# Will this change to a Trainium2 kernel pass its check?

The kernel runs 3 model parts in a row (gemma, jetmoe, whisper) on the 8 cores of one Trainium2 chip. It is written with Tile and Bass and kept as a source tree under src/, which a build step joins into one file. The check builds it, runs it in the instruction-level simulator with the race detector on, and compares the outputs with a reference. The source before the change passes.

## The change

~~~diff
--- a/src/jetmoe/combine.py
+++ b/src/jetmoe/combine.py
@@ -27,11 +27,11 @@
         copy(k.nc, name, k.mine[in_batch(g)[0]][:, cols], k.sums[b][:])
 def hand_on(k, i):
     spread_rows(k.ex, k.x_next, k.mine[i][0 : OWN // TB, :], batch_columns(i))
-def collect(k, i):
+def collect(k, i, b):
     cols, own = batch_columns(i), OWN // TB
-    def pieces(rank):
-        return [(k.y[ts(rank, own), b, cols], k.mine[i][ts(b, own), :]) for b in range(TB)]
-    k.ex_root.root(pieces, [k.y[:]], own=True, wait=False)
+    k.ex_root.root(
+        lambda rank: [(k.y[ts(rank, own), b, cols], k.mine[i][ts(b, own), :])], [k.y[:]], own=True, wait=False
+    )
 def store(k, b):
     for _, rank in k.net.peers.arms([SP]):
         if not rank:
--- a/src/jetmoe/order.py
+++ b/src/jetmoe/order.py
@@ -121,10 +121,9 @@
     with k.tc.If(flag > 0):
         recompute_dense(k)
 def open_root(k):
-    k.ex_root = Exchange(k.net, [k.y[:]], sends=len(BATCHES), lanes=len(BATCHES), stream="root")
-def collect_rows(k):
-    for i in range(len(BATCHES)):
-        collect(k, i)
+    k.ex_root = Exchange(k.net, [k.y[:]], sends=len(BATCHES) * TB, lanes=len(BATCHES), stream="root")
+def collections(k):
+    return [lambda i=i, b=b: collect(k, i, b) for b in range(TB) for i in range(len(BATCHES))]
 def collected(k):
     k.ex_root.root_arrived([k.y[:]])
     return [lambda _, b=b: store(k, b) for b in range(TB)]
--- a/src/schedule.py
+++ b/src/schedule.py
@@ -13,7 +13,6 @@
         jetmoe_to_whisper(j, w)
         whisper.self_attention(w)
         whisper.self_output(w)
-        jetmoe.collect_rows(j)
         whisper.cross_attention(w)
         whisper.cross_mixing(w)
         whisper.cross_output(w, stores=lambda: jetmoe.collected(j))
@@ -53,4 +52,5 @@
     jetmoe.fallback(j)
     whisper.connect(w, jetmoe.handed(j))
     jetmoe.open_root(j)
+    w.drips += jetmoe.collections(j)
 
--- a/src/whisper/order.py
+++ b/src/whisper/order.py
@@ -26,6 +26,10 @@
         super().__init__(program, "whisper", Space(program.arena, "whisper", WHISPER, WHISPER_BANKS))
         self.mark = {}
         self.oT = None
+        self.drips = []
+def drip(k, n=1):
+    for _ in range(min(n, len(k.drips))):
+        k.drips.pop(0)()
 def prepare(k):
     k.remote = remote_tiles(k)
     load_early(k)
@@ -65,6 +69,7 @@
     more_constants(k)
     evacuate_qk(k)
     swap_c(k)
+    drip(k)
     project_qkv(k, 2)
     self_transposes(k)
     run("M0 T21")
@@ -79,6 +84,7 @@
     warm(1, 0)
     self_mix(k, (0, 1))
     gather_mixO(k)
+    drip(k)
     run("T40")
     self_transposes_c(k)
     run("K30")
@@ -89,6 +95,7 @@
     warm(1, 4)
     self_mix(k, (2,))
     gather_mixC(k)
+    drip(k, 2)
 def self_output(k):
     run = k.background.run
     row_tables(k)
@@ -97,6 +104,7 @@
     k.background.settle()
     k.res1 = residual(k, k.xb, 4, 0, "res1")
     o_projection(k, lambda: run("T41 M2"), lambda: run("norms"))
+    drip(k)
     run("K40 T50 T51 K41 K50 K51 M4 v_bias")
     fold_cq(k)
 def value(k, f, load=2):
@@ -109,24 +117,29 @@
     swap_k(k, 0, 4)
     spread_cq(k)
     swap_k(k, 4, 6)
+    drip(k, 2)
     bg.loads += k.stream.one_by_one(late_weights(k))
     run("V00 V01", load=2)
     cross_q(k)
     run("V10 V11", load=2)
     swap_cq(k)
+    drip(k)
     cross_q_tiles(k)
     bg.settle()
     k.kv_banks[:] = KV_BANKS_BESIDE_SCORES
     k.res2 = residual(k, k.x1f, 5, 2, "res2", more=6)
     swap_v(k, 0, 2)
+    drip(k, 2)
     cross_scores(k, 0)
     cross_qc_tile(k)
     cross_softmax(k, 0)
     value(k, 2)
+    drip(k)
     cross_scores(k, 1)
     cross_softmax(k, 1)
     k.nc.scalar.preload_act_table_set("gelu_apprx_tanh_and_others")
     value(k, 3)
+    drip(k)
     value(k, 4, load=0)
     cross_norm(k, 0)
     value(k, 5, load=0)
@@ -148,6 +161,7 @@
     fold_up(k, (0, 1, 2))
     co_projection(k, lambda: warm(2, 3))
     fold_up(k, (3, 4))
+    assert not k.drips
     k.background.loads += stores()
     k.background.load_rest(k.mark["x2s"])
     final_residual(k)
~~~

## Review

The diff splits the root collection into one send per batch and row group, and raises sends in open_root to len(BATCHES) * TB while lanes stays len(BATCHES). Where are Exchange, ex_root, root_arrived, BATCHES and TB defined and used in src/?

~~~text
$ grep -rnE 'class Exchange|Exchange\(|ex_root|root_arrived|BATCHES\b.*=|^TB\b|\bTB =|def root|OWN =|lanes' src
src/jetmoe/config.py:3:TB = T // P
src/jetmoe/config.py:13:OWN = T // N_CORES
src/jetmoe/config.py:29:BATCHES = ((0,), (1,), (2, 3))
src/jetmoe/config.py:30:DOWN = (
src/jetmoe/order.py:76:    k.ex = Exchange(k.net, remote, sends=3 + len(BATCHES) + 2, lanes=len(BATCHES) + 1)
src/jetmoe/order.py:124:    k.ex_root = Exchange(k.net, [k.y[:]], sends=len(BATCHES), lanes=len(BATCHES), stream="root")
src/jetmoe/order.py:129:    k.ex_root.root_arrived([k.y[:]])
src/jetmoe/combine.py:34:    k.ex_root.root(pieces, [k.y[:]], own=True, wait=False)
src/whisper/order.py:43:    k.ex = Exchange(k.net, [tile[:] for tile in k.remote], sends=20, lanes=1, tally=True)
src/gemma/order.py:28:    k.ex = Exchange(k.net, [tile[:] for tile in early], sends=24, lanes=6, stream="early")
src/gemma/order.py:116:    k.ex_hid = Exchange(k.net, [tile[:] for tile in k.hid.values()], sends=12, lanes=5, stream="hid")
src/gemma/order.py:147:    k.ex_out = Exchange(k.net, [tile[:] for tile in (*k.y_all, k.rows["z"], k.zg_all)], sends=9, lanes=9, stream="out")
src/common/exchange.py:14:class Exchange:
src/common/exchange.py:15:    def __init__(self, net, buffers, sends, lanes, stream=None, tally=False):
src/common/exchange.py:17:        self.block = net.block(buffers, sends + lanes, stream)
src/common/exchange.py:19:        slots = list(self.cc.sems)[-(sends + lanes) :]
src/common/exchange.py:20:        self.arrivals, self.lanes, self.tally = slots[:sends], slots[sends:], tally
src/common/exchange.py:27:        lane = self.lanes.pop(0)
src/common/exchange.py:28:        self.lanes.append(lane)
src/common/exchange.py:76:    def root(self, pieces, buffers, lane=True, own=False, wait=True):
src/common/exchange.py:93:    def root_arrived(self, buffers):
~~~

The grep placed the Exchange class in src/common/exchange.py from line 14, with root at 76 and root_arrived at 93; lanes are popped and appended at 27 and 28, so they rotate. What do the lane reuse, the arrival counts and the waits look like when sends exceed lanes?

~~~text
$ cat -n src/common/exchange.py | sed -n '1,80p'
1	import concourse.bass as bass
2	from concourse.kernels.custom_comms import collective
3	from src.common.base import ALL, ALU
4	from src.common.peers import Peers
5	RING = 51
6	EVERY_ENGINE = 16
7	class Net:
8	    def __init__(self, tc):
9	        self.tc, self.nc, self.peers, self.opened = tc, tc.nc, Peers(tc), 0
10	    def block(self, buffers, slots, stream):
11	        n = slots if self.opened else RING
12	        self.opened += 1
13	        return self.tc.collective(replica_groups=ALL, shared_outs=list(buffers), sems=n, stream=stream)
14	class Exchange:
15	    def __init__(self, net, buffers, sends, lanes, stream=None, tally=False):
16	        self.tc, self.nc, self.peers = net.tc, net.nc, net.peers
17	        self.block = net.block(buffers, sends + lanes, stream)
18	        self.cc = self.block.__enter__()
19	        slots = list(self.cc.sems)[-(sends + lanes) :]
20	        self.arrivals, self.lanes, self.tally = slots[:sends], slots[sends:], tally
21	        self.unread = []
22	        self.to_root = []
23	        self.at_root = []
24	    def _lane(self, wanted=True):
25	        if not wanted:
26	            return None
27	        lane = self.lanes.pop(0)
28	        self.lanes.append(lane)
29	        while not self.tally and any(u[0] is lane for u in self.unread):
30	            self._settle_oldest()
31	        return lane
32	    def _close(self):
33	        if self.block is not None:
34	            self.block.__exit__(None, None, None)
35	            self.block = None
36	    def _sent(self, lane, count, sources):
37	        self._close()
38	        if lane is not None:
39	            self.unread.append((lane, count, sources))
40	    @property
41	    def last_send(self):
42	        return self.cc.last_trigger
43	    def everyone(self, dst, src, announce=True, lane=True, **pattern):
44	        arrived, lane = self.arrivals.pop(0), self._lane(lane)
45	        how = {} if lane is None else {"local_sem": lane}
46	        inc = self.cc.remote_dma_broadcast_einops(dst, src, remote_sem=arrived, **how, **pattern)
47	        self._sent(lane, self.nc.gpsimd.remote_dma_broadcast_local_sem_inc, [src])
48	        if announce:
49	            self.announce((arrived, inc, [dst]))
50	        return arrived, inc, [dst]
51	    def scatter(self, dst, src, pattern, **how):
52	        return self.everyone(dst, src, rearrange=pattern, **how)
53	    def gather(self, dst, src):
54	        free = " ".join("abcd"[: len(src.shape) - 1])
55	        return self.everyone(dst, src, repeat=f"R p {free} -> S p R {free}")
56	    def announce(self, arrival):
57	        sem, inc, buffers = arrival
58	        self.cc.wait_inc(sem, inc, acquire=buffers)
59	    def _transfer(self, to, mask, pieces, arrived):
60	        pieces = [([src], [bass.Dst(dst, rid=to.rid, pnc=to.pnc, write_sem=arrived.sem)]) for dst, src in pieces]
61	        return bass.RemoteDMATransfer(dma_engine_mask=mask, pieces=pieces, alu_op=bass.HOSTGEN_ALU_COPY)
62	    def pair(self, moves):
63	        arrived, lane = self.arrivals.pop(0), self._lane()
64	        share = EVERY_ENGINE // len(moves(0))
65	        for arm, rank in self.peers.arms():
66	            transfers = []
67	            for n, (flip, pieces) in enumerate(moves(rank % 2)):
68	                to, mask = self.peers.reach(arm, rank ^ flip)
69	                mine = sum(1 << e for e in range(n * share, (n + 1) * share))
70	                assert mask & mine == mine, (arm.logical, mask)
71	                transfers.append(self._transfer(to, mine, pieces, arrived))
72	            self.cc.remote_dma_fused(transfers, local_sem=lane)
73	        every = [piece for parity in range(2) for _, pieces in moves(parity) for piece in pieces]
74	        self._sent(lane, EVERY_ENGINE, [src for _, src in every])
75	        self.announce((arrived, EVERY_ENGINE, [dst for dst, _ in every]))
76	    def root(self, pieces, buffers, lane=True, own=False, wait=True):
77	        arrived, lane = self.arrivals.pop(0), self._lane(lane)
78	        if lane is not None:
79	            self.to_root.append((lane, [src for _, src in pieces(0)]))
80	        for arm, rank in self.peers.arms():
~~~

Exchange rotates lanes at lines 24 to 31, and the guard at 29 looks into self.unread, whereas root appends to self.to_root at 79, so lane reuse by root is possibly unguarded. How does root send, count and wait after line 80, and does root_arrived match the new count of sends?

~~~text
$ cat -n src/common/exchange.py | sed -n '76,140p'
76	    def root(self, pieces, buffers, lane=True, own=False, wait=True):
77	        arrived, lane = self.arrivals.pop(0), self._lane(lane)
78	        if lane is not None:
79	            self.to_root.append((lane, [src for _, src in pieces(0)]))
80	        for arm, rank in self.peers.arms():
81	            to, mask = self.peers.reach(arm, 0)
82	            if rank or own:
83	                how = {} if lane is None else {"local_sem": lane}
84	                self.cc.remote_dma_fused([self._transfer(to, mask, pieces(rank), arrived)], **how)
85	            if not rank and wait:
86	                self._wait_at_root(arrived, own, mask, buffers)
87	        self._close()
88	        if not wait:
89	            self.at_root.append((arrived, own))
90	    def _wait_at_root(self, arrived, own, mask, buffers):
91	        increments = self.peers.root_increments + own * mask.bit_count()
92	        self.cc.wait_inc(arrived, increments, acquire=list(buffers))
93	    def root_arrived(self, buffers):
94	        for arm, rank in self.peers.arms():
95	            mask = self.peers.reach(arm, 0)[1]
96	            for (read, sources), (_, own) in zip(self.to_root, self.at_root):
97	                if rank or own:
98	                    self.cc.wait_inc(read, mask.bit_count(), acquire_for_writing=sources, block_collective=True)
99	            for arrived, own in () if rank else self.at_root:
100	                self._wait_at_root(arrived, own, mask, buffers)
101	        self.at_root, self.to_root = [], []
102	    def _settle_oldest(self):
103	        lane, count, sources = self.unread.pop(0)
104	        self.cc.wait_inc(lane, count, acquire_for_writing=sources, block_collective=True)
105	    def release(self, tile):
106	        while any(src.tensor.name == tile[:].tensor.name for u in self.unread for src in u[2]):
107	            self._settle_oldest()
108	    def settle(self):
109	        if self.tally and self.unread:
110	            sources = [src for u in self.unread for src in u[2]]
111	            self.unread = [(self.unread[0][0], sum(u[1] for u in self.unread), sources)]
112	        while self.unread:
113	            self._settle_oldest()
114	def sum_over_cores(tc, part, total):
115	    collective(tc, "AllReduce", ALU.add, ALL, ins=[part], outs=[total])
116	def gather_over_cores(tc, part, every):
117	    collective(tc, "AllGather", ALU.bypass, ALL, ins=[part], outs=[every])
~~~

Line 97 to 98 showed one wait per recorded send on its lane, each for mask.bit_count(), and root never fills self.unread, so line 29 never settles a lane for it. How does the library treat wait_inc and remote_dma_fused local_sem when one semaphore has several increments outstanding?

~~~text
$ grep -rnE 'def wait_inc|def remote_dma_fused|class RemoteDMATransfer|block_collective|def collective\(|last_trigger|SemaphoreRace|semaphore race|sem.*race' lib/concourse
(library or docs, not printed)
~~~

The exchange lines leave the lane counts open while T, P, TB and the drips decide how many sends fall on a lane. What value does T have, and which lines touch k.mine, k.y and the calls around collected?

~~~text
$ grep -rnE '^(T|P|N_CORES|D|H)(,| =)|\bT, |\.mine\b|k\.y\b|k\.y =|collect|open_root|\bhanded\b' src
src/jetmoe/config.py:2:T = 512
src/jetmoe/config.py:4:D = 2048
src/jetmoe/fallback.py:11:from src.jetmoe.config import batch_columns, CAP, D, E, EPS, N_BANKS, ND, NF, OWN, T, TB, WIN
src/jetmoe/fallback.py:43:        self.mine = tile("hid", "mine", [P, E], F32)
src/jetmoe/fallback.py:48:    own, every = k.nc.dram_tensor("dense_own", [OWN, D], BF16), k.nc.dram_tensor("dense_x", [T, D], BF16)
src/jetmoe/fallback.py:56:    dve.tensor_tensor(s.mine[:], s.gates[:], k.is_mine[:], ALU.mult)
src/jetmoe/fallback.py:57:    dve.tensor_reduce(s.weight[:], s.mine[:], AX.X, ALU.add)
src/jetmoe/fallback.py:93:    part = nc.dram_tensor("dense_part", [T, D], F32)
src/jetmoe/fallback.py:94:    total = nc.dram_tensor("dense_total", [T, D], F32)
src/jetmoe/fallback.py:117:    for i, mine in enumerate(k.mine):
src/jetmoe/order.py:8:from src.jetmoe.combine import collect, copy_sums, finish_sums, hand_on, send_rows, start_sums, store
src/jetmoe/order.py:36:def receive(k, handed):
src/jetmoe/order.py:37:    k.x = handed.columns(D)
src/jetmoe/order.py:123:def open_root(k):
src/jetmoe/order.py:124:    k.ex_root = Exchange(k.net, [k.y[:]], sends=len(BATCHES), lanes=len(BATCHES), stream="root")
src/jetmoe/order.py:125:def collect_rows(k):
src/jetmoe/order.py:127:        collect(k, i)
src/jetmoe/order.py:128:def collected(k):
src/jetmoe/order.py:129:    k.ex_root.root_arrived([k.y[:]])
src/jetmoe/order.py:131:def handed(k):
src/jetmoe/plan.py:31:    k.mine = [
src/jetmoe/combine.py:27:        copy(k.nc, name, k.mine[in_batch(g)[0]][:, cols], k.sums[b][:])
src/jetmoe/combine.py:29:    spread_rows(k.ex, k.x_next, k.mine[i][0 : OWN // TB, :], batch_columns(i))
src/jetmoe/combine.py:30:def collect(k, i):
src/jetmoe/combine.py:33:        return [(k.y[ts(rank, own), b, cols], k.mine[i][ts(b, own), :]) for b in range(TB)]
src/jetmoe/combine.py:34:    k.ex_root.root(pieces, [k.y[:]], own=True, wait=False)
src/jetmoe/combine.py:38:            k.stream.store([(k.out[ts(b, P), :], k.y[:, b, :])])
src/whisper/cross_attn.py:6:from src.whisper.config import HF, NA, NB, SCALE, T, TC
src/whisper/config.py:2:T = 96
src/whisper/config.py:3:D = 1280
src/whisper/mlp.py:19:    pt = k.bank("x2_turned", [T, 2, 80])
src/whisper/mlp.py:21:    k.res3 = k.tile("work", "res3", [T, CW], F32)
src/whisper/mlp.py:28:    dg = k.tile("work", "ln3_dg", [T, 2, 2, T])
src/whisper/mlp.py:31:    bc_ps, ident = [], k.const.ident[:T, :T]
src/whisper/mlp.py:36:        bc_ps.append(spread_diagonals(k, "ln3", [dg[:, c, n, :] for n in range(2)], k.const.ones[:T, :]))
src/whisper/mlp.py:54:    st = k.tile("work", "ln3_tot", [T, 4], F32)
src/whisper/mlp.py:58:    rstd = k.tile("work", "ln3_rstd", [T, 1], F32)[:]
src/whisper/mlp.py:106:    ps = k.bank("reduce", [T, CW])
src/whisper/mlp.py:109:    k.yc = k.tile("work", "yc", [T, CW])
src/whisper/order.py:51:def connect(k, handed):
(90 lines in all)
~~~

TB divides T = 512, and the drips send each batch once per b, so three lanes are reused in turn while waits stay at root_arrived. The grep pointed to lib/concourse/tile.py lines 727 to 806 for wait_inc. Does one wait take a running target or a clearing count?

~~~text
$ cat -n lib/concourse/tile.py | sed -n '727,806p'
(library or docs, not printed)
~~~

Lines 727 to 806 showed a declared gain per wait, executed on Pool when block_collective is set; whether it is a running target was not shown. The new root block takes 15 slots instead of 6 (12 plus 3), so slots of a neighbour may shift. In which order are the blocks opened, and what lies between open_root and collected?

~~~text
$ cat -n src/schedule.py | sed -n '1,60p'
1	from src.common.steps import run
2	from src.gemma import order as gemma
3	from src.jetmoe import order as jetmoe
4	from src.whisper import order as whisper
5	def run_layers(program):
6	    with program.tc.manual_schedule():
7	        g, j, w = gemma.Gemma(program), jetmoe.Jetmoe(program), whisper.Whisper(program)
8	        gemma.attention(g)
9	        gemma.first_group(g)
10	        gemma_to_jetmoe(g, j)
11	        jetmoe.before_routed(j)
12	        jetmoe.routed(j)
13	        jetmoe_to_whisper(j, w)
14	        whisper.self_attention(w)
15	        whisper.self_output(w)
16	        jetmoe.collect_rows(j)
17	        whisper.cross_attention(w)
18	        whisper.cross_mixing(w)
19	        whisper.cross_output(w, stores=lambda: jetmoe.collected(j))
20	def gemma_to_jetmoe(g, j):
21	    mlp, tail = gemma.other_groups(g), gemma.output(g, first=jetmoe.D)
22	    run(mlp, 1)
23	    jetmoe.begin(j)
24	    run(mlp)
25	    run(tail, 1)
26	    jetmoe.prefetch(j, after=g.hidden_sent)
27	    jetmoe.receive(j, gemma.handed(g))
28	    for t in range(3):
29	        run(tail, 1)
30	        if t == 0:
31	            jetmoe.load_routed(j, 1)
32	        jetmoe.route(j, t)
33	    gemma.store(g, 0)
34	    gemma.store(g, 1)
35	    run(tail, 1)
36	    jetmoe.tile_ahead(j, 0, between=lambda: run(tail, 1))
37	    jetmoe.tile_ahead(j, 1)
38	    run(tail, 1)
39	    jetmoe.load_routed(j, 2, after=g.last_finished)
40	    jetmoe.last_tiles(j)
41	    run(tail)
42	    jetmoe.connect(j)
43	    gemma.store(g, 2)
44	    gemma.store(g, 3)
45	    jetmoe.load_routed(j, 3)
46	def jetmoe_to_whisper(j, w):
47	    head, tail = whisper.prepare(w), jetmoe.combine(j)
48	    run(head, 1)
49	    run(tail, 1)
50	    head.send(j.rows_sent)
51	    run(tail)
52	    run(head)
53	    jetmoe.fallback(j)
54	    whisper.connect(w, jetmoe.handed(j))
55	    jetmoe.open_root(j)
~~~

The drips run between sends, so the slots that Tile hands out and the rule for one semaphore with several sends decide the result. Where does the library hand out slots in ring order, refuse a slot in two hands, and turn remote_wait_inc gains into targets?

~~~text
$ grep -rnE '_refuse_a_slot_in_two_hands|_token_that_waits_out|def remote_wait_inc|collective_wait_slots|next_slot|_slot_ring|cumulative|running (total|count)|local_sem.*(several|earlier|same slot|more than)|ring of|in turn' lib/concourse/tile.py
(library or docs, not printed)
~~~

Schedule lines 53 to 55 open root after whisper.connect; the ring is documented in lib/concourse/tile.py near 2337, its target rule was not shown. The first hazard is that each lane collects four sends awaited piecewise. What do the docs say of several outstanding sends on one semaphore and of the semaphore race?

~~~text
$ grep -rnE '[Ss]emaphore ?[Rr]ace|local_sem|in flight.*semaphore|semaphore.*in flight|intermediate (value|count)|partial (count|sum)|different increments' docs
(library or docs, not printed)
~~~

The grep pointed to 05-dma-engines.md line 152: with two transfers in flight on one semaphore, a lower target can be met before the earlier one has landed. Each root lane now has TB sends and TB separate waits, which is that shape. What does remote_dma_fused, pointed to at lib/concourse/tile.py line 1141, say about local_sem reuse?

~~~text
$ cat -n lib/concourse/tile.py | sed -n '1141,1215p'
(library or docs, not printed)
~~~

The guard at exchange lines 29 and 30 never sees root's lanes, so no wait separates two sends of one lane; the library rule is still open. The earlier grep pointed to lib/concourse/race_detector.pyi line 42 for SemaphoreRace. Does the detector name a wait that other increments can meet?

~~~text
$ cat -n lib/concourse/race_detector.pyi | sed -n '1,80p'
(library or docs, not printed)
~~~

The stub lists the class SemaphoreRace without its rule, and remote_dma_fused sends local_sem to the class text. The grep pointed to tile.py lines 604 to 655 for the collective class, where a wait on everything sent on a slot is named. Does that text allow several sends on a slot with separate waits?

~~~text
$ cat -n lib/concourse/tile.py | sed -n '626,705p'
(library or docs, not printed)
~~~

The class text does not settle the case: its warning at lines 653 and 654 concerns sends that follow a wait which Pool does not execute, whereas the waits of root_arrived are executed and come after all the root sends. Slot placement and the REBASE order stay open. Does the check report the lane reuse as a semaphore race?

## Verdict

1. The change splits each batch's root send into TB sends, with sends=len(BATCHES)*TB and lanes=len(BATCHES). T = 512; BATCHES has three entries.
2. Arrivals: exchange.py:77 pops a fresh arrival slot per send, and lines 99-100 wait on each, so arrival counts do not mix.
3. Lanes: before, three sends used three lanes, one increment set per lane. Now lines 27-28 rotate the three lanes, and each carries TB sends, one for each b.
4. Guard: line 29 settles a lane only if self.unread holds it. root appends to self.to_root (line 79), never calling _sent, so no wait separates two sends on a lane.
5. root_arrived (lines 96-98) then waits once per send for mask.bit_count(). The first wait on a lane can be met by a mix of engine increments from several sends. The DMA page at line 152 describes this kind of mix-up for two DMAs in flight on one semaphore. settle sums the counts of a tally exchange into one wait; root_arrived does not.
6. Drips: the hunks request 1+1+2+1+2+1+2+1+1 sends, likely emptying the list before the assertion.
7. Open: slot overlap after the block grows from 6 to 15, Pool order against other streams, REBASE placement, and the lifetime of k.mine and k.y; none was closed by lines read.
8. The lane reuse weighs most: the race detector likely reports a semaphore race.

Forecast: semaphore race.

## The check

~~~text
tile_stack_gemma_jetmoe_whisper.py: 50 modules, 3088 lines
E   concourse.bass_interp.WorkerRaceCondition: Worker process crashed during simulation: 2 (exit code 1), 3 (exit code 1), 4 (exit code 1), 5 (exit code 1), 6 (exit code 1), 7 (exit code 1), 8 (exit code 1)
E   Worker 2 raised bass_rust.SemaphoreRace: Pool (I-11953) waits for semaphore $133 collective_32_88 >= 48, which can be met by Pool (I-8490) (incremented it to 48) and also by Pool (I-10668) (incremented it to 96): on hardware the wait may pass after either.
E   (The other workers' errors are in this exception's `raised`, and on stderr.)
1 failed
~~~

## Finding the cause

The answer held: Worker 2 raised SemaphoreRace on semaphore $133 of collective_32_88, a wait for 48 that increments to 48 and to 96 both meet. It remains to tie it to a lane. Which lines of check.log name I-11953, I-8490, I-10668 or the semaphore, and with which source lines?

~~~text
$ grep -rnE 'I-11953|I-8490|I-10668|exchange\.py|combine\.py|SemaphoreRace|I-[0-9]+\) waits' check.log
30:bass_rust.SemaphoreRace: Pool (I-11893) waits for semaphore $133 collective_32_88 >= 40, which can be met by Pool (I-8486) (incremented it to 40) and also by Pool (I-10664) (incremented it to 64): on hardware the wait may pass after either.
44:bass_rust.SemaphoreRace: Pool (I-11905) waits for semaphore $133 collective_32_88 >= 40, which can be met by Pool (I-8487) (incremented it to 40) and also by Pool (I-10665) (incremented it to 64): on hardware the wait may pass after either.
58:bass_rust.SemaphoreRace: Pool (I-11953) waits for semaphore $133 collective_32_88 >= 48, which can be met by Pool (I-8490) (incremented it to 48) and also by Pool (I-10668) (incremented it to 96): on hardware the wait may pass after either.
72:bass_rust.SemaphoreRace: Pool (I-11917) waits for semaphore $133 collective_32_88 >= 40, which can be met by Pool (I-8488) (incremented it to 40) and also by Pool (I-10666) (incremented it to 64): on hardware the wait may pass after either.
86:bass_rust.SemaphoreRace: Pool (I-11965) waits for semaphore $133 collective_32_88 >= 48, which can be met by Pool (I-8491) (incremented it to 48) and also by Pool (I-10669) (incremented it to 96): on hardware the wait may pass after either.
100:bass_rust.SemaphoreRace: Pool (I-11881) waits for semaphore $133 collective_32_88 >= 40, which can be met by Pool (I-8485) (incremented it to 40) and also by Pool (I-10663) (incremented it to 64): on hardware the wait may pass after either.
114:bass_rust.SemaphoreRace: Pool (I-11977) waits for semaphore $133 collective_32_88 >= 48, which can be met by Pool (I-8492) (incremented it to 48) and also by Pool (I-10670) (incremented it to 96): on hardware the wait may pass after either.
129:E   Worker 2 raised bass_rust.SemaphoreRace: Pool (I-11953) waits for semaphore $133 collective_32_88 >= 48, which can be met by Pool (I-8490) (incremented it to 48) and also by Pool (I-10668) (incremented it to 96): on hardware the wait may pass after either.
~~~

All seven messages name $133: waits for 40 with rivals at 40 and 64, or for 48 with rivals at 48 and 96. With four sends of 8 or 16 each, 32 + 4*8 = 64 and 32 + 4*16 = 96, likely the steps. Does the log tell the source line of the waiting instruction or of the trigger?

~~~text
$ cat -n check.log | sed -n '1,60p'
1	INFO:   [tile-dce] test_tile_stack_gemma_jetmoe_whisper: removed unused tile 'gemma_y_mine3' (IR name 'gemma_y_mine3_3478', tag 'offset=161472 bytes=576 bufs=1 align_bytes=32_sbuf_95', space SB): no instruction reads or writes it
2	INFO:   [tile-sched] seeded slot tags at schedule_block entry: 425
3	INFO: coresim phase load the stock activation tables: 0.72s wall, 0.44s cpu in this process
4	INFO: coresim shared blob: 0.11GiB/core x 8 cores = 0.86GiB (poisoned at alloc) less 0.30GiB of inputs used in place; top mems: jetmoe_w_up=0.01GiB, jetmoe_w_gate=0.01GiB, jetmoe_w_down=0.01GiB, gemma_w_up=0.00GiB, gemma_w_gate=0.00GiB, gemma_w_down=0.00GiB, dense_total=0.00GiB, dense_part=0.00GiB; the run needs 0.6GiB (extra 0.0GiB), 0.6GiB fits
5	INFO: coresim phase allocate and poison shared mems (171 mems): 0.23s wall, 1.49s cpu in this process
6	INFO: forking 8 workers as a tree
7	Worker: 1, cores: [0]
8	Worker: 2, cores: [1]
9	Worker: 3, cores: [2]
10	Worker: 4, cores: [3]
11	Worker: 5, cores: [4]
12	Worker: 6, cores: [5]
13	Worker: 7, cores: [6]
14	Worker: 8, cores: [7]
15	INFO: coresim phase fork 8 workers: 0.14s wall, 0.11s cpu in this process
16	INFO: coresim phase copy 0.2 GB of inputs into 8 cores (0.3 GB used in place): 0.06s wall, 0.12s cpu in this process
17	Worker 8 failed:
30	bass_rust.SemaphoreRace: Pool (I-11893) waits for semaphore $133 collective_32_88 >= 40, which can be met by Pool (I-8486) (incremented it to 40) and also by Pool (I-10664) (incremented it to 64): on hardware the wait may pass after either.
31	Worker 5 failed:
44	bass_rust.SemaphoreRace: Pool (I-11905) waits for semaphore $133 collective_32_88 >= 40, which can be met by Pool (I-8487) (incremented it to 40) and also by Pool (I-10665) (incremented it to 64): on hardware the wait may pass after either.
45	Worker 2 failed:
58	bass_rust.SemaphoreRace: Pool (I-11953) waits for semaphore $133 collective_32_88 >= 48, which can be met by Pool (I-8490) (incremented it to 48) and also by Pool (I-10668) (incremented it to 96): on hardware the wait may pass after either.
59	Worker 6 failed:
~~~

The size of each step depends on the engine mask of an arm, which root_arrived counts with bit_count. Which lines of src/common/peers.py define reach, the masks and root_increments?

~~~text
$ grep -rnE . src/common/peers.py
1:from concourse.libnrt import ArmIdentity
2:from concourse.replica_groups import get_dma_mask_from_physical
3:from src.common.base import N_CORES, POOL
4:ARMS = 128
5:class Peers:
6:    def __init__(self, tc):
7:        self.tc = tc
8:        self.cores = [ArmIdentity(i, n=ARMS) for i in range(ARMS)]
9:        self.by_logical = {core.logical: core for core in self.cores}
10:        sums = {
11:            sum(self.reach(self.by_logical[chip + r], 0)[1].bit_count() for r in range(1, N_CORES))
12:            for chip in range(0, ARMS, N_CORES)
13:        }
14:        (self.root_increments,) = sums
15:    def arms(self, engines=(POOL,)):
16:        for arm in self.tc.SwitchCoreId(list(engines), n=ARMS):
17:            yield arm, arm.logical % N_CORES
18:    def registers(self, engine, queue, values):
19:        nc = self.tc.nc
20:        regs = {name: nc.alloc_register(engine=engine, name="core_" + name) for name in values}
21:        for _, rank in self.arms([engine]):
22:            for name, value in values.items():
23:                queue.reg_mov(regs[name], value(rank))
24:        most = {name: max(value(r) for r in range(N_CORES)) for name, value in values.items()}
25:        return {
26:            name: nc.snap(reg, engines=[engine], donate=True, min_val=0, max_val=most[name])
27:            for name, reg in regs.items()
28:        }
29:    def reach(self, arm, rank):
30:        to = self.by_logical[arm.logical - arm.logical % N_CORES + rank].pa
31:        return to, get_dma_mask_from_physical(arm.pa.phys, to.phys)
~~~

The log gave no source line for the Pool wait, and peers.py line 31 shows the engine mask set by the two cores, so its bit count may differ between senders. The steps of 8 and 16 stay inferred from 40 to 64 and 48 to 96. Does one summed wait per lane in root_arrived remove the race?

Pool waits for slot $133 at 40 or 48, while further Pool increments take it to 64 or 96. The diff raises root sends to len(BATCHES)*TB, which is 3*4, but keeps three lanes, so exchange.py lines 27 and 28 give each lane four sends. The guard at line 29 searches unread, whereas root line 79 records to_root, so nothing settles the lane between them. root_arrived, lines 96 to 98, then waits for each send alone, the first for one mask count. Four sends fit both ends: 40 - 8 = 32 and 32 + 4*8 = 64; 48 - 16 = 32 and 32 + 4*16 = 96. The first target can thus be met by any of four unfinished sends. The call in order.py open_root with sends=len(BATCHES) * TB and lanes=len(BATCHES) set it off; $133 is likely such a lane.

~~~diff
--- a/src/common/exchange.py
+++ b/src/common/exchange.py
@@ -93,9 +93,19 @@
     def root_arrived(self, buffers):
         for arm, rank in self.peers.arms():
             mask = self.peers.reach(arm, 0)[1]
-            for (read, sources), (_, own) in zip(self.to_root, self.at_root):
-                if rank or own:
-                    self.cc.wait_inc(read, mask.bit_count(), acquire_for_writing=sources, block_collective=True)
+            for lane in self.lanes:
+                sent = [
+                    sources
+                    for (read, sources), (_, own) in zip(self.to_root, self.at_root)
+                    if read is lane and (rank or own)
+                ]
+                if sent:
+                    self.cc.wait_inc(
+                        lane,
+                        len(sent) * mask.bit_count(),
+                        acquire_for_writing=[src for sources in sent for src in sources],
+                        block_collective=True,
+                    )
             for arrived, own in () if rank else self.at_root:
                 self._wait_at_root(arrived, own, mask, buffers)
         self.at_root, self.to_root = [], []
~~~

The summed wait per lane asks for the full count of its four sends, which no subset of them can reach, so the semaphore race on $133 should vanish. The check likely passes with the early, split sends kept; a remaining risk is the placement of the larger slot block, which no read line has closed.

~~~text
tile_stack_gemma_jetmoe_whisper.py: 50 modules, 3098 lines
Relative error of output 0 in the simulator: 7.891e-03
Relative error of output 1 in the simulator: 8.938e-03
Relative error of output 2 in the simulator: 1.002e-02
1 passed
~~~

## Why

In src/jetmoe/order.py the change raises the root sends from len(BATCHES) to len(BATCHES) * TB but keeps three lanes, so the rotation in src/common/exchange.py, lines 27 and 28, gives each lane TB sends. The guard at line 29 searches unread, while root records its sends in to_root, so it settles none of them. root_arrived then waited for each send by itself. The run raised SemaphoreRace on $133: in worker 2, a Pool wait for 48 could be met by an increment to 48 or by one to 96. Replacing those waits by one summed wait per lane, with nothing else edited, made the check pass; no printed line names $133 as a root lane. On these root lanes, one send with its own wait held, several with a wait each failed, and several with one summed wait held.

Read before the verdict: src/common/exchange.py:1-80, src/common/exchange.py:76-140, lib/concourse/tile.py:727-806, src/schedule.py:1-60, lib/concourse/tile.py:1141-1215, lib/concourse/race_detector.pyi:1-80, lib/concourse/tile.py:626-705.
